# Will this change to a Trainium2 kernel pass its check?

The kernel runs 3 model parts in a row (unet, mamba780, pythia1b) on the 8 cores of one Trainium2 chip. It is written with Tile and Bass and kept as a source tree under src/, which a build step joins into one file. The check builds it, runs it in the instruction-level simulator with the race detector on, and compares the outputs with a reference. The source before the change passes.

## The change

~~~diff
--- a/src/loads.py
+++ b/src/loads.py
@@ -42,7 +42,9 @@
 def project(k):
     return 7, by_chunk(k.s.wmo, k.i["mamba780_w_o"][:, :], 3) + by_chunk(k.s.pup, k.i["pythia1b_w_up"][:, :], 8)
 def tail(k):
-    return 2, by_chunk(k.s.pk, k.i["pythia1b_w_k"][:, :], 2) + by_chunk(k.s.pv, k.i["pythia1b_w_v"][:, :], 2)
+    return 2, by_chunk(k.s.pk, k.i["pythia1b_w_k"][:, :], 2)
+def tail_out(k):
+    return 4, by_chunk(k.s.pv, k.i["pythia1b_w_v"][:, :], 2)
 def norm(k):
     return 6, cache(k.s.val, k.i["pythia1b_v_past"]) + by_chunk(k.s.po, k.i["pythia1b_w_o"][:, :], 2) + by_chunk(k.s.pdown, k.i["pythia1b_w_down"][:, :], 8)
 
--- a/src/mamba/intake.py
+++ b/src/mamba/intake.py
@@ -16,7 +16,6 @@
     mine = bass.ds(k.pid * OUT, OUT)
     nc.sync.dma_start(out=s.xres24[:], in_=k.y0d[CUT:T, mine])
     nc.sync.dma_start(out=s.xres[:], in_=k.y0d[0:T, mine].rearrange("(a p) c -> p a c", p=128))
-    nc.sync.dma_start(out=k.o[0][:, :], in_=k.y0d[:, 0:1280])
 def repeat(k):
     for n in range(2):
         for a in range(5):
--- a/src/mamba/output.py
+++ b/src/mamba/output.py
@@ -1,13 +1,14 @@
-from src.common import exchange
+from src.common import exchange, stream
 from src.common.types import OP, X
 from src.mamba.config import EPS, OUT, TAIL
 INNER = 3072
-def tail(k):
+def tail(k, loads):
     nc, s = k.nc, k.s
     with exchange.opened(k, [s.mg24all[:], s.ss24all[:]], 2) as cc:
         exchange.gather(k, cc, [(s.mg24all[:], s.mg24[:].rearrange("p n t -> p (n t)"), "R p f -> S p R f", None), (s.ss24all[:], s.ss24[:], "R p f -> S (R p) f", None)])
     done = {(k.pe, 2): [s.mg24all[:], s.ss24all[:], s.onesf[:], s.wmo[:]], (k.dve, 2): [s.y1t[:], s.r24[:], s.xres24[:], *k.whole(6, 7)], (k.pool, 1): [s.r24[:], s.mhalf[:]]}
     with k.tc.tile_critical(name="mamba_tail_out", done=done):
+        stream.issue(k, done, loads, [(k.pe, 1)])
         for c in range(24):
             m = nc.tensor.matmul(k.bank(6, TAIL, OUT), lhsT=s.mg24all[:, c // 3, TAIL * (c % 3) : TAIL * (c % 3) + TAIL], rhs=s.wmo[:, c, :], start=c == 0, stop=c == 23)
         m.then_inc(k.pe, 1)
--- a/src/pythia/heads.py
+++ b/src/pythia/heads.py
@@ -13,27 +13,28 @@
         for n in tiles:
             for c in range(CHUNKS):
                 m = t.matmul(k.bank(7, 128, B, B * n), lhsT=s.pup[:, c, 128 * n : 128 * n + 128], rhs=s.hm[:, c, :], start=c == 0, stop=c == CHUNKS - 1)
-        m.then_inc(k.pe, 1)
+        return m
     for n in range(4):
+        m = columns(n)
+    m.then_inc(k.pe, 1)
+    for n in (4, 5):
         m = columns(n)
     m.then_inc(k.pe, 1)
     t.wait_ge(k.dve, 1)
     t.matmul(k.bank(5, 128, 2 * B).rearrange("p (n b) -> p n b", b=B), lhsT=s.pswap[:], rhs=s.qkv[:, 0:4:2, :], start=True, stop=True).then_inc(k.pe, 1)
-    for n in (4, 5):
-        m = columns(n)
-    m.then_inc(k.pe, 1)
-    hidden(range(0, 4))
+    hidden(range(0, 4)).then_inc(k.pe, 1)
     t.wait_ge(k.dve, 4)
     for b in range(B):
         for e in range(2):
             m = t.matmul(k.bank(5, 128, 1, b), lhsT=s.kt[:, e, b, :], rhs=s.qb[:, e, b : b + 1], start=e == 0, stop=e == 1)
     m.then_inc(k.pe, 1)
+    hidden(range(4, 6))
     t.wait_ge(k.dve, 6)
     for e in range(2):
         t.matmul(k.bank(6, B, 1, S), lhsT=s.prod[:, e, :], rhs=s.onesf[:, 0:1], start=e == 0, stop=e == 1)
     t.wait_ge(k.dve, 7)
     t.matmul(k.bank(6, B, S), lhsT=s.st[:], rhs=s.identf[:], start=True, stop=True).then_inc(k.pe, 1)
-    hidden(range(4, 8))
+    hidden(range(6, 8)).then_inc(k.pe, 1)
     t.wait_ge(k.dve, 10)
     t.matmul(k.bank(5, 128, B), lhsT=s.pp[:, 0:S], rhs=s.ident[0:B, 0:B], start=True, stop=True)
     t.wait_ge(k.dve, 11)
@@ -53,14 +54,14 @@
         v.tensor_tensor(dst, src, s.vp[:, b0 : b0 + n].unsqueeze(2).broadcast_to([128, n, B]), OP.add).then_inc(k.dve, 1)
     v.wait_ge(k.pe, 1)
     biased(s.qkv[:, 0:4, :], 6, 0, 4, bq)
-    v.wait_ge(k.pe, 2)
+    v.wait_ge(k.pe, 3)
     v.tensor_scalar(s.rtmp[:], k.bank(5, 128, 2 * B).rearrange("p (n b) -> p n b", b=B), sin, None, OP.mult).then_inc(k.dve, 1)
     v.wait_ge(k.dve, 2)
     v.scalar_tensor_tensor(turned, turned, cos, s.rtmp[:], OP.mult, OP.add).then_inc(k.dve, 1)
     v.wait_ge(k.dve, 3)
     v.tensor_scalar(s.qb[:], s.qkv[:, 0:2, :], SCALE, None, OP.mult).then_inc(k.dve, 1)
     v.scalar_tensor_tensor(s.prod[:], s.qkv[:, 0:2, :], SCALE, s.qkv[:, 2:4, :], OP.mult, OP.mult).then_inc(k.dve, 1)
-    v.wait_ge(k.pe, 3)
+    v.wait_ge(k.pe, 2)
     biased(s.qkv[:, 4:6, :], 6, 4, 2, bq + 4)
     v.wait_ge(k.pe, 5)
     v.tensor_copy(s.st[:], k.bank(5, 128, B)).then_inc(k.dve, 1)
--- a/src/pythia/intake.py
+++ b/src/pythia/intake.py
@@ -2,6 +2,7 @@
 from src.common import exchange, stream
 from src.common.types import OP
 from src.common.vectors import COLS
+from src.common.warm import busy
 from src.pythia.config import B, EPS
 def receive(k):
     s = k.s
@@ -12,7 +13,7 @@
     nc, s = k.nc, k.s
     v = nc.vector
     used = [s.yg[:], s.lst[:], s.lmv[:], s.pn[:], s.hwa[:], s.hwm[:], s.vp[:]]
-    done = {(k.pe, 1): [s.pn[:], s.ident[:]], (k.dve, 10): [s.ha[:]], (k.dve, 14): [s.hm[:], *used, *k.whole(5)], (k.pool, 1): [s.lmv[:], s.mhalf[:]]}
+    done = {(k.pe, 1): [s.pn[:], s.ident[:], s.ones[:], *k.whole(6)], (k.dve, 10): [s.ha[:]], (k.dve, 14): [s.hm[:], *used, *k.whole(5)], (k.pool, 1): [s.lmv[:], s.mhalf[:]]}
     with k.tc.tile_critical(name="pythia_norm", done=done):
         stream.issue(k, done, loads, [(k.dve, 1)])
         for c in range(3):
@@ -27,6 +28,7 @@
         nc.gpsimd.tensor_tensor(s.lmv[:, 3:4], s.lmv[:, 2:3], s.mhalf[0:B], OP.pow).then_inc(k.pool, 1)
         v.wait_ge(k.pool, 1)
         v.tensor_scalar(s.pn[:], s.yg[:, 0:1536], s.lmv[:, 0:1], s.lmv[:, 3:4], OP.subtract, OP.mult).then_inc(k.dve, 1)
+        busy(k, 16, 6)
         nc.tensor.wait_ge(k.dve, 7)
         for c in range(12):
             m = nc.tensor.matmul(k.bank(5, 128, B, B * c), lhsT=s.pn[:, 128 * c : 128 * c + 128], rhs=s.ident[0:B, 0:B], start=True, stop=True)
--- a/src/schedule.py
+++ b/src/schedule.py
@@ -35,7 +35,7 @@
     m_in.local_moves(k)
     m_tail.tail(k, loads.tail(k))
     gates.gate(k, 0)
-    m_out.tail(k)
+    m_out.tail(k, loads.tail_out(k))
     p_in.receive(k)
     cache.turn_keys(k, 6, 12, (6, 7))
     gates.gate(k, 1)
@@ -43,6 +43,7 @@
     gates.grams(k)
 def pythia(k):
     p_in.norm(k, loads.norm(k))
+    k.nc.sync.dma_start(out=k.o[0][:, :], in_=k.y0d[:, 0:1280])
     ssd.mix(k)
     heads.heads(k)
     p_in.residual(k)
~~~

## Review

Nothing has been printed yet except the diff, which reorders the tensor-engine increments in src/pythia/heads.py and swaps vector waits 2 and 3. What are the complete orders of increments and waits in heads.py before the change, and which tiles and banks do both engines touch?

~~~text
$ cat -n src/pythia/heads.py | sed -n '1,80p'
1	from src.common.tables import ahead
2	from src.common.types import FN, OP, X
3	from src.common.vectors import COLS
4	from src.pythia.config import B, CHUNKS, S, SCALE, UP
5	def tensor_engine(k):
6	    s, t = k.s, k.nc.tensor
7	    def columns(n):
8	        w, e = (s.pq, s.pk, s.pv)[n // 2], n % 2
9	        for c in range(CHUNKS):
10	            m = t.matmul(k.bank(6, 128, B, B * n), lhsT=w[:, c, 128 * e : 128 * e + 128], rhs=s.ha[:, c, :], start=c == 0, stop=c == CHUNKS - 1)
11	        return m
12	    def hidden(tiles):
13	        for n in tiles:
14	            for c in range(CHUNKS):
15	                m = t.matmul(k.bank(7, 128, B, B * n), lhsT=s.pup[:, c, 128 * n : 128 * n + 128], rhs=s.hm[:, c, :], start=c == 0, stop=c == CHUNKS - 1)
16	        m.then_inc(k.pe, 1)
17	    for n in range(4):
18	        m = columns(n)
19	    m.then_inc(k.pe, 1)
20	    t.wait_ge(k.dve, 1)
21	    t.matmul(k.bank(5, 128, 2 * B).rearrange("p (n b) -> p n b", b=B), lhsT=s.pswap[:], rhs=s.qkv[:, 0:4:2, :], start=True, stop=True).then_inc(k.pe, 1)
22	    for n in (4, 5):
23	        m = columns(n)
24	    m.then_inc(k.pe, 1)
25	    hidden(range(0, 4))
26	    t.wait_ge(k.dve, 4)
27	    for b in range(B):
28	        for e in range(2):
29	            m = t.matmul(k.bank(5, 128, 1, b), lhsT=s.kt[:, e, b, :], rhs=s.qb[:, e, b : b + 1], start=e == 0, stop=e == 1)
30	    m.then_inc(k.pe, 1)
31	    t.wait_ge(k.dve, 6)
32	    for e in range(2):
33	        t.matmul(k.bank(6, B, 1, S), lhsT=s.prod[:, e, :], rhs=s.onesf[:, 0:1], start=e == 0, stop=e == 1)
34	    t.wait_ge(k.dve, 7)
35	    t.matmul(k.bank(6, B, S), lhsT=s.st[:], rhs=s.identf[:], start=True, stop=True).then_inc(k.pe, 1)
36	    hidden(range(4, 8))
37	    t.wait_ge(k.dve, 10)
38	    t.matmul(k.bank(5, 128, B), lhsT=s.pp[:, 0:S], rhs=s.ident[0:B, 0:B], start=True, stop=True)
39	    t.wait_ge(k.dve, 11)
40	    t.matmul(k.bank(5, 128, B, 32), lhsT=s.ones[0:B, :], rhs=s.dg[:], start=True, stop=True).then_inc(k.pe, 1)
41	    t.wait_ge(k.dve, 12)
42	    for b in range(B):
43	        for e in range(2):
44	            m = t.matmul(k.bank(6, 128, 1, B * e + b), lhsT=s.val[:, b, 128 * e : 128 * e + 128], rhs=s.ptk[:, b : b + 1], start=True, stop=True)
45	    m.then_inc(k.pe, 1)
46	def vector_engine(k):
47	    s, v = k.s, k.nc.vector
48	    bq, bu = COLS["b_q"][0], COLS["b_up"][0]
49	    cos, sin = (s.vp[:, COLS[n][0] : COLS[n][0] + 1] for n in ("cos", "sin"))
50	    turned = s.qkv[:, 0:4:2, :]
51	    def biased(dst, bank, n0, n, b0):
52	        src = k.bank(bank, 128, B * n, B * n0).rearrange("p (n b) -> p n b", b=B)
53	        v.tensor_tensor(dst, src, s.vp[:, b0 : b0 + n].unsqueeze(2).broadcast_to([128, n, B]), OP.add).then_inc(k.dve, 1)
54	    v.wait_ge(k.pe, 1)
55	    biased(s.qkv[:, 0:4, :], 6, 0, 4, bq)
56	    v.wait_ge(k.pe, 2)
57	    v.tensor_scalar(s.rtmp[:], k.bank(5, 128, 2 * B).rearrange("p (n b) -> p n b", b=B), sin, None, OP.mult).then_inc(k.dve, 1)
58	    v.wait_ge(k.dve, 2)
59	    v.scalar_tensor_tensor(turned, turned, cos, s.rtmp[:], OP.mult, OP.add).then_inc(k.dve, 1)
60	    v.wait_ge(k.dve, 3)
61	    v.tensor_scalar(s.qb[:], s.qkv[:, 0:2, :], SCALE, None, OP.mult).then_inc(k.dve, 1)
62	    v.scalar_tensor_tensor(s.prod[:], s.qkv[:, 0:2, :], SCALE, s.qkv[:, 2:4, :], OP.mult, OP.mult).then_inc(k.dve, 1)
63	    v.wait_ge(k.pe, 3)
64	    biased(s.qkv[:, 4:6, :], 6, 4, 2, bq + 4)
65	    v.wait_ge(k.pe, 5)
66	    v.tensor_copy(s.st[:], k.bank(5, 128, B)).then_inc(k.dve, 1)
67	    v.wait_ge(k.pe, 6)
68	    v.reduce_max(s.sm[:, 0:1], k.bank(6, B, S + 1), axis=X, negate=True).then_inc(k.dve, 1)
69	    v.wait_ge(k.act, 1)
70	    v.reciprocal(s.sm[:, 2:3], s.sm[:, 1:2]).then_inc(k.dve, 1)
71	    v.wait_ge(k.dve, 9)
72	    v.tensor_scalar(s.pp[:, 0 : S + 1], s.pex[:], s.sm[:, 2:3], None, OP.mult).then_inc(k.dve, 1)
73	    v.wait_ge(k.dve, 10)
74	    v.tensor_scalar(s.dg[:], s.ident[0:B, 0:B], s.pp[:, S : S + 1], None, OP.mult).then_inc(k.dve, 1)
75	    v.wait_ge(k.pe, 8)
76	    v.tensor_copy(s.ptk[:], k.bank(5, 128, B)).then_inc(k.dve, 1)
77	    v.tensor_tensor(s.mixf[:], s.qkv[:, 4:6, :], k.bank(5, 128, B, 32).unsqueeze(1).broadcast_to([128, 2, B]), OP.mult).then_inc(k.dve, 1)
78	    biased(s.up[:], 7, 0, UP, bu)
79	    v.wait_ge(k.pe, 9)
80	    v.wait_ge(k.dve, 13)
~~~

The tensor engine increments k.pe nine times in lines 17-45 and the vector waits name pe 1, 2, 3, 5, 6, 8 and 9; tiles and banks are listed. Hazards: columns 4 and 5 of bank 6 are now written beside the vector read of bank 6, and completion counts for s.pv and s.pup may be stale. What do the rest of heads.py and its completion list state?

~~~text
$ cat -n src/pythia/heads.py | sed -n '78,130p'
78	    biased(s.up[:], 7, 0, UP, bu)
79	    v.wait_ge(k.pe, 9)
80	    v.wait_ge(k.dve, 13)
81	    v.tensor_tensor(s.mixk[:], s.mixf[:], k.bank(6, 128, 2 * B).rearrange("p (e b) -> p e b", b=B), OP.add).then_inc(k.dve, 1)
82	def heads(k):
83	    nc, s = k.nc, k.s
84	    inner = [s.qkv[:], s.qb[:], s.prod[:], s.st[:], s.pp[:], s.dg[:], s.ptk[:], s.ident[:]]
85	    done = {(k.pe, 3): [s.pq[:], s.pk[:], s.pv[:], s.ha[:]], (k.pe, 7): [s.pup[:], s.hm[:]],
86	            (k.pe, 9): [s.pswap[:], s.identf[:], s.ones[:], s.onesf[:], s.kt[:], s.val[:], *inner, *k.whole(5)],
87	            (k.dve, 15): [*inner, s.vp[:], s.rtmp[:], s.sm[:], s.pex[:], s.mixf[:], s.up[:], s.mixk[:], *k.whole(5, 6, 7)],
88	            (k.act, 2): [s.hid[:], s.up[:], s.pex[:], s.sm[:], s.spare[:], s.mhalf[:]]}
89	    with k.tc.tile_critical(name="pythia_heads", done=done):
90	        tensor_engine(k)
91	        vector_engine(k)
92	        nc.scalar.wait_ge(k.dve, 8)
93	        nc.scalar.activation(s.pex[:], k.bank(6, B, S + 1), FN.Exp, bias=s.sm[:, 0:1], accum_out=s.sm[:, 1:2]).then_inc(k.act, 1)
94	        ahead(k, FN.Gelu_apprx_tanh)
95	        nc.scalar.wait_ge(k.dve, 14)
96	        nc.scalar.activation(s.hid[:], s.up[:], FN.Gelu_apprx_tanh).then_inc(k.act, 1)
~~~

The heads.py lines show the counts on pe and the bank 6 sharing, while loading of s.pv moves to stream.issue in src/mamba/output.py. Hazard: the s.pv copy may share bytes or a queue with earlier readers. Which lines of src/ define issue, by_chunk, busy, whole, bank, and use y0d, pv or the loads?

~~~text
$ grep -rnE 'def (issue|by_chunk|busy|whole|bank|cache|turn_keys|critical)\b|y0d|\bpv\b|busy\(|stream\.issue' src
src/main.py:25:    k.y0d = nc.dram_tensor("y0_rows", [512, 1536], BF)
src/mamba/intake.py:15:    nc.sync.dma_start(out=k.y0d[:, 1280:1536], in_=k.y0d[:, 0:256])
src/mamba/intake.py:17:    nc.sync.dma_start(out=s.xres24[:], in_=k.y0d[CUT:T, mine])
src/mamba/intake.py:18:    nc.sync.dma_start(out=s.xres[:], in_=k.y0d[0:T, mine].rearrange("(a p) c -> p a c", p=128))
src/mamba/intake.py:19:    nc.sync.dma_start(out=k.o[0][:, :], in_=k.y0d[:, 0:1280])
src/mamba/tail.py:13:        stream.issue(k, done, loads)
src/mamba/project.py:97:            stream.issue(k, done, loads, [(k.dve, 10)])
src/pythia/intake.py:17:        stream.issue(k, done, loads, [(k.dve, 1)])
src/pythia/plan.py:6:    ("pv", "w_pythia", 16384, (128, 16, 256), BF),
src/pythia/cache.py:1:def turn_keys(k, first, last, banks):
src/pythia/heads.py:8:        w, e = (s.pq, s.pk, s.pv)[n // 2], n % 2
src/pythia/heads.py:85:    done = {(k.pe, 3): [s.pq[:], s.pk[:], s.pv[:], s.ha[:]], (k.pe, 7): [s.pup[:], s.hm[:]],
src/common/warm.py:2:    busy(k, n, bank).then_inc(k.pe, 1)
src/common/warm.py:3:def busy(k, n, bank):
src/common/kit.py:15:    def bank(self, b, rows=128, cols=512, at=0):
src/common/kit.py:18:    def whole(self, *numbers):
src/common/stream.py:3:def issue(k, done, loads, gate=()):
src/unet/proj.py:18:                    busy(k, 12, 6)
src/unet/proj.py:51:    rows = k.y0d[:, 0:1280].rearrange("(a p) c -> p a c", p=128)
src/unet/conv.py:52:            stream.issue(k, done, loads, [(k.pe, 3)])
src/unet/conv.py:56:            busy(k, 8, 6)
src/unet/attention.py:42:            busy(k, 2, 6)
src/unet/attention.py:58:    mix(0), busy(k, 3, 6), turn(1), second(1, 0, 14), second(1, 1, 14), second(1, 2, 14), back(0), second(1, 3, 15), busy(k, 2, 6), mix(1), busy(k, 3, 6), back(1), busy(k, 6, 6)
src/unet/attention.py:100:            stream.issue(k, done, loads, [(k.pe, 3)])
src/unet/attention.py:101:            stream.issue(k, done, behind, [(k.pe, 16)])
src/unet/qkv.py:14:        stream.issue(k, done, loads, [(k.pe, 1)])
src/loads.py:11:def by_chunk(w, src, n):
src/loads.py:15:def cache(w, src):
src/loads.py:45:    return 2, by_chunk(k.s.pk, k.i["pythia1b_w_k"][:, :], 2) + by_chunk(k.s.pv, k.i["pythia1b_w_v"][:, :], 2)
~~~

The completion list of heads.py lines 85-88 keeps pe 3 for pq, pk, pv and ha, and pe 7 for pup and hm. The grep places issue in src/common/stream.py line 3 and w_pythia as the pool of pv in src/pythia/plan.py line 6. How does issue order its copies, what does its gate wait for, and what does done gain?

~~~text
$ cat -n src/common/stream.py | sed -n '1,40p'
1	SLOTS = 16
2	DEPTH = 3
3	def issue(k, done, loads, gate=()):
4	    first, units = loads
5	    for sem, value in gate:
6	        k.nc.sync.wait_ge(sem, value)
7	    for n, (tensor, dst, src) in enumerate(units):
8	        if n >= DEPTH:
9	            k.nc.sync.wait_ge(k.ring[(first + n - DEPTH) % SLOTS], 16)
10	        k.nc.sync.dma_start(out=dst, in_=src).then_inc(k.ring[(first + n) % SLOTS], 16)
11	        done[(k.ring[(first + n) % SLOTS], 16)] = [tensor[:]]
12	def together(k, done, slot, tensor, parts, queue):
13	    for dst, src in parts:
14	        queue.dma_start(out=dst, in_=src).then_inc(k.small[slot], 16)
15	    done[(k.small[slot], 16 * len(parts))] = [tensor[:]]
16	def vectors(k, name, loads, more=(0, [])):
17	    done = {}
18	    with k.tc.tile_critical(name=name, done=done):
19	        issue(k, done, more)
20	        for slot, tensor, parts in loads:
21	            together(k, done, slot, tensor, parts, k.nc.sync)
22	def start(k, x, first, weights):
23	    done = {}
24	    with k.tc.tile_critical(name="first_loads", done=done):
25	        issue(k, done, x)
26	        for slot, tensor, parts in first:
27	            together(k, done, slot, tensor, parts, k.nc.scalar)
28	        issue(k, done, weights, [(k.small[slot], 16 * len(parts))])
~~~

The same grep shows only one line of src/pythia/plan.py, with pv at 16384 in w_pythia, so sharing is not settled. Which other tiles does w_pythia or another area hold, with what offsets and sizes, and where are areas with names beginning w_ laid out?

~~~text
$ grep -rnE '"w_|w_pythia' src
src/main.py:12:    spec |= {"unet_" + n: last[2] for n in ("x", "time", "w_o")}
src/main.py:13:    spec |= {"unet_" + n: last[3] for n in ("w_c1", "w_c2")}
src/main.py:15:    spec |= {"mamba780_" + n: last[2] for n in ("w_z", "w_dt", "w_o")}
src/main.py:17:    spec |= {"pythia1b_" + n: last[2] for n in ("w_q", "w_k", "w_v", "w_up")}
src/main.py:18:    spec |= {"pythia1b_" + n: (ALL, None) for n in ("w_o", "w_down")}
src/mamba/plan.py:3:    ("wz", "w_mamba", 0, (128, 12, 384), BF),
src/mamba/plan.py:4:    ("wmo", "w_mamba", 9216, (128, 24, 192), BF),
src/mamba/plan.py:5:    ("wu", "w_mamba", 18432, (128, 12, 384), BF),
src/mamba/plan.py:6:    ("wdt", "w_mamba", 33024, (128, 12, 6), BF),
src/mamba/plan.py:7:    ("wdb", "w_mamba", 33184, (128, 12, 128), BF),
src/mamba/plan.py:11:    ("mgall2", "w_mamba", 0, (128, 8, 384), BF),
src/mamba/plan.py:13:    ("sel5", "w_unet", 15616, (26, 5, 128), BF),
src/mamba/plan.py:15:    ("bcall", "w_unet", 4096, (32, 8, 384), BF),
src/pythia/plan.py:3:    ("pdown", "w_unet", 0, (128, 8, 2048), BF),
src/pythia/plan.py:4:    ("pq", "w_pythia", 0, (128, 16, 256), BF),
src/pythia/plan.py:5:    ("pk", "w_pythia", 8192, (128, 16, 256), BF),
src/pythia/plan.py:6:    ("pv", "w_pythia", 16384, (128, 16, 256), BF),
src/pythia/plan.py:7:    ("pup", "w_pythia", 24576, (128, 16, 1024), BF),
src/pythia/plan.py:8:    ("kn", "w_unet", 18432, (128, 24, 256), BF),
src/pythia/plan.py:9:    ("po", "w_pythia", 57344, (128, 2, 2048), BF),
src/pythia/plan.py:10:    ("kt", "w_pythia", 65536, (128, 2, 24, 128), BF),
src/pythia/plan.py:11:    ("val", "w_mamba", 18432, (128, 24, 256), BF),
src/pythia/plan.py:15:    ("hwa", "w_mamba", 33184, (128, 16, 24), F32),
src/pythia/plan.py:16:    ("ha", "w_mamba", 34720, (128, 16, 24), BF),
src/pythia/plan.py:17:    ("hwm", "w_unet", 32768, (128, 16, 24), F32),
src/pythia/plan.py:20:    ("qkv", "w_mamba", 30720, (128, 6, 24), F32),
src/pythia/plan.py:21:    ("qb", "w_mamba", 31296, (128, 2, 24), BF),
src/pythia/plan.py:22:    ("rtmp", "w_mamba", 31392, (128, 2, 24), F32),
src/pythia/plan.py:23:    ("prod", "w_mamba", 31584, (128, 2, 24), F32),
src/pythia/plan.py:24:    ("st", "w_mamba", 31776, (128, 24), F32),
src/pythia/plan.py:25:    ("pex", "w_mamba", 31872, (24, 129), F32),
src/pythia/plan.py:26:    ("pp", "w_mamba", 32416, (24, 130), BF),
src/pythia/plan.py:27:    ("sm", "w_mamba", 32704, (24, 4), F32),
src/pythia/plan.py:28:    ("ptk", "w_mamba", 32736, (128, 24), BF),
src/pythia/plan.py:29:    ("dg", "w_mamba", 32800, (24, 24), BF),
src/pythia/plan.py:30:    ("mixf", "w_mamba", 32864, (128, 2, 24), F32),
src/pythia/plan.py:31:    ("mixk", "w_mamba", 33056, (128, 2, 24), BF),
src/pythia/plan.py:32:    ("hid", "w_mamba", 33152, (128, 8, 24), BF),
src/pythia/plan.py:33:    ("up", "w_pythia", 0, (128, 8, 24), F32),
src/pythia/plan.py:34:    ("part", "w_pythia", 768, (128, 384), F32),
(72 lines in all)
~~~

The earlier grep for issue and y0d shows src/mamba/intake.py line 19 copying y0d to the first output and src/loads.py lines 11 and 15 defining by_chunk and cache. Which queues do the loads use, and what do the leading numbers such as 2 and 4 of the returned pairs mean beside the other loads?

~~~text
$ cat -n src/loads.py | sed -n '1,50p'
1	def rows(src, c):
2	    return src.rearrange("(p c) n -> p c n", c=c)
3	def taps(w, src):
4	    return [(w, w[:, j], rows(src[j], 10)) for j in (1, 0, 2)]
5	def attention(k, n, own, sh):
6	    src, w = k.i["unet_w_" + n], k.s.wqkv
7	    return [(w, w[:, :, own : own + 128], rows(k.own(src[:, :], 128), 10)), (w, w[:, :, sh : sh + 64], rows(k.shared(src[:, :]), 10))]
8	def repeated(w, src, cuts):
9	    main = rows(src[0:1280], 10)
10	    return [(w, w[:, lo:hi, :], main[:, lo:hi, :]) for lo, hi in cuts] + [(w, w[:, 10:12, :], rows(src[1280:1536], 2))]
11	def by_chunk(w, src, n):
12	    chunks = src.rearrange("(c p) n -> p c n", p=128)
13	    step = chunks.shape[1] // n
14	    return [(w, w[:, step * i : step * i + step, :], chunks[:, step * i : step * i + step, :]) for i in range(n)]
15	def cache(w, src):
16	    by_position = src[:, 0].rearrange("b s e -> s b e")
17	    return [(w, w[:, b : b + 8, :], by_position[:, b : b + 8, :]) for b in (0, 8, 16)]
18	def start(k):
19	    return 0, [(k.s.xt, k.s.xt[:], k.i["unet_x"][:, :].rearrange("(a p) c -> p a c", p=128))]
20	def first(k):
21	    return 1, taps(k.s.wc1, k.i["unet_w_c1"])
22	def second(k):
23	    return 4, attention(k, "q", 0, 256)[0:1] + attention(k, "k", 128, 320)[0:1]
24	def conv0(k):
25	    return 6, taps(k.s.wc2, k.i["unet_w_c2"]) + attention(k, "q", 0, 256)[1:] + attention(k, "k", 128, 320)[1:] + attention(k, "v", 384, 512)[0:1]
26	def conv1(k):
27	    s, out = k.s, k.i["unet_w_o"]
28	    by_head = out[0:1024, :].rearrange("(r h p) n -> h p r n", h=2, p=64)
29	    return 12, (attention(k, "v", 384, 512)[1:] + [(s.wos, s.wos[:], out[1024:1280, :].rearrange("(i p) n -> p i n", p=64)), (s.wo0, s.wo0[:], by_head[0]), (s.wo1, s.wo1[:], by_head[1])]
30	                + by_chunk(k.s.pq, k.i["pythia1b_w_q"][:, :], 2))
31	def qkv(k):
32	    s, i = k.s, k.i
33	    u, half = i["mamba780_w_u"], [(0, 5), (5, 10)]
34	    low = u[:, k.low()]
35	    return 2, (repeated(s.wdt, i["mamba780_w_dt"][:, :], [(0, 10)]) + repeated(s.wu, k.own(u[:, :], 384), half)
36	               + [(s.wdb, s.wdb[:, 0:10, 96:128], rows(low[0:1280], 10)), (s.wdb, s.wdb[:, 10:12, 96:128], rows(low[1280:1536], 2))])
37	def scores(k):
38	    s, i = k.s, k.i
39	    return 10, repeated(s.wz, i["mamba780_w_z"][:, :], [(0, 5), (5, 10)])
40	def keys(k):
41	    return 13, cache(k.s.kn, k.i["pythia1b_k_past"])
42	def project(k):
43	    return 7, by_chunk(k.s.wmo, k.i["mamba780_w_o"][:, :], 3) + by_chunk(k.s.pup, k.i["pythia1b_w_up"][:, :], 8)
44	def tail(k):
45	    return 2, by_chunk(k.s.pk, k.i["pythia1b_w_k"][:, :], 2) + by_chunk(k.s.pv, k.i["pythia1b_w_v"][:, :], 2)
46	def norm(k):
47	    return 6, cache(k.s.val, k.i["pythia1b_v_past"]) + by_chunk(k.s.po, k.i["pythia1b_w_o"][:, :], 2) + by_chunk(k.s.pdown, k.i["pythia1b_w_down"][:, :], 8)
~~~

The results show issue waiting on the sync queue at its gate, adding ring slots to done, and pv at bytes 16384 of w_pythia; slots 4 and 5 stay with pv and norm starts at 6. Complete lists of w_pythia were cut at 40 lines. From the diff in src/pythia/intake.py: what precedes busy on the tensor engine, and what reads bank 6 and ones there?

~~~text
$ cat -n src/pythia/intake.py | sed -n '1,60p'
1	import concourse.bass as bass
2	from src.common import exchange, stream
3	from src.common.types import OP
4	from src.common.vectors import COLS
5	from src.pythia.config import B, EPS
6	def receive(k):
7	    s = k.s
8	    dst = s.yg[:, 0:1536].rearrange("b (r f) -> b r f", r=8)
9	    with exchange.opened(k, [dst], 1) as cc:
10	        exchange.gather(k, cc, [(dst, s.y1t[:], "R p f -> S p R f", None)])
11	def norm(k, loads):
12	    nc, s = k.nc, k.s
13	    v = nc.vector
14	    used = [s.yg[:], s.lst[:], s.lmv[:], s.pn[:], s.hwa[:], s.hwm[:], s.vp[:]]
15	    done = {(k.pe, 1): [s.pn[:], s.ident[:]], (k.dve, 10): [s.ha[:]], (k.dve, 14): [s.hm[:], *used, *k.whole(5)], (k.pool, 1): [s.lmv[:], s.mhalf[:]]}
16	    with k.tc.tile_critical(name="pythia_norm", done=done):
17	        stream.issue(k, done, loads, [(k.dve, 1)])
18	        for c in range(3):
19	            v.bn_stats(s.lst[:, c, :], s.yg[:, 512 * c : 512 * c + 512]).then_inc(k.dve, 1)
20	        v.wait_ge(k.dve, 1)
21	        v.tensor_copy(s.lst[:, 3, :], s.lst[:, 0, :]).then_inc(k.dve, 1)
22	        v.wait_ge(k.dve, 4)
23	        v.bn_aggr(s.lmv[:, 0:2], s.lst[:]).then_inc(k.dve, 1)
24	        v.wait_ge(k.dve, 5)
25	        v.tensor_scalar(s.lmv[:, 2:3], s.lmv[:, 1:2], EPS, None, OP.add).then_inc(k.dve, 1)
26	        nc.gpsimd.wait_ge(k.dve, 6)
27	        nc.gpsimd.tensor_tensor(s.lmv[:, 3:4], s.lmv[:, 2:3], s.mhalf[0:B], OP.pow).then_inc(k.pool, 1)
28	        v.wait_ge(k.pool, 1)
29	        v.tensor_scalar(s.pn[:], s.yg[:, 0:1536], s.lmv[:, 0:1], s.lmv[:, 3:4], OP.subtract, OP.mult).then_inc(k.dve, 1)
30	        nc.tensor.wait_ge(k.dve, 7)
31	        for c in range(12):
32	            m = nc.tensor.matmul(k.bank(5, 128, B, B * c), lhsT=s.pn[:, 128 * c : 128 * c + 128], rhs=s.ident[0:B, 0:B], start=True, stop=True)
33	        m.then_inc(k.pe, 1)
34	        v.wait_ge(k.pe, 1)
35	        turned = k.bank(5, 128, 12 * B).rearrange("p (c b) -> p c b", b=B)
36	        for n, (dst, hw, g, b) in enumerate(((s.ha, s.hwa, "g_a", "b_a"), (s.hm, s.hwm, "g_m", "b_m"))):
37	            g0, b0 = COLS[g][0], COLS[b][0]
38	            for lo, hi in ((0, 12), (12, 16)):
39	                v.tensor_tensor(hw[:, lo:hi, :], turned[:, 0 : hi - lo, :], s.vp[:, g0 + lo : g0 + hi].unsqueeze(2).broadcast_to([128, hi - lo, B]), OP.mult).then_inc(k.dve, 1)
40	            v.wait_ge(k.dve, 9 + 3 * n)
41	            v.tensor_tensor(dst[:], hw[:], s.vp[:, b0 : b0 + 16].unsqueeze(2).broadcast_to([128, 16, B]), OP.add).then_inc(k.dve, 1)
42	        v.tensor_copy(s.yg[:, 1536:2048], s.yg[:, 0:512]).then_inc(k.dve, 1)
43	def residual(k):
44	    nc, s = k.nc, k.s
45	    for n, name in enumerate(("b_o", "b_down")):
46	        nc.sync.dma_start(out=s.bsl[:, n, :], in_=k.i["pythia1b_" + name][:].unsqueeze(0).broadcast_to([B, 256]))
47	    nc.sync.dma_start(out=s.xsl[:], in_=s.yg[:, bass.ds(k.pid * 256, 256)])
48	    with k.tc.tile_critical(name="pythia_residual", done={(k.dve, 2): [s.xb[:], s.bsl[:], s.xsl[:]]}):
49	        nc.vector.tensor_tensor(s.xb[:], s.bsl[:, 0, :], s.bsl[:, 1, :], OP.add).then_inc(k.dve, 1)
50	        nc.vector.wait_ge(k.dve, 1)
51	        nc.vector.tensor_tensor(s.xb[:], s.xb[:], s.xsl[:], OP.add).then_inc(k.dve, 1)
~~~

The intake lines show that pe is raised once, on line 33, and waited on at line 34; busy would stand ahead of the wait at line 30, while bank 5 alone is read by the vector engine. From the busy call in the diff, whose definition an earlier result put at src/common/warm.py line 3: which operands, bank area and increments does busy use?

~~~text
$ grep -rnE . src/common/warm.py
1:def warm(k, n, bank):
2:    busy(k, n, bank).then_inc(k.pe, 1)
3:def busy(k, n, bank):
4:    for _ in range(n):
5:        m = k.nc.tensor.matmul(k.bank(bank), lhsT=k.s.ident[:], rhs=k.s.ones[:, 0:1].broadcast_to([128, 512]), start=True, stop=True)
6:    return m
~~~

The warm.py lines show that busy writes the whole of the given bank from ident and ones and raises no semaphore; the (pe, 1) entry in the changed done covers ones and bank 6. The diff inserts stream.issue with gate (pe, 1) in src/mamba/output.py: which sync work stands behind it, who raises pe, and is pe 1 free of other increments?

~~~text
$ cat -n src/mamba/output.py | sed -n '1,50p'
1	from src.common import exchange
2	from src.common.types import OP, X
3	from src.mamba.config import EPS, OUT, TAIL
4	INNER = 3072
5	def tail(k):
6	    nc, s = k.nc, k.s
7	    with exchange.opened(k, [s.mg24all[:], s.ss24all[:]], 2) as cc:
8	        exchange.gather(k, cc, [(s.mg24all[:], s.mg24[:].rearrange("p n t -> p (n t)"), "R p f -> S p R f", None), (s.ss24all[:], s.ss24[:], "R p f -> S (R p) f", None)])
9	    done = {(k.pe, 2): [s.mg24all[:], s.ss24all[:], s.onesf[:], s.wmo[:]], (k.dve, 2): [s.y1t[:], s.r24[:], s.xres24[:], *k.whole(6, 7)], (k.pool, 1): [s.r24[:], s.mhalf[:]]}
10	    with k.tc.tile_critical(name="mamba_tail_out", done=done):
11	        for c in range(24):
12	            m = nc.tensor.matmul(k.bank(6, TAIL, OUT), lhsT=s.mg24all[:, c // 3, TAIL * (c % 3) : TAIL * (c % 3) + TAIL], rhs=s.wmo[:, c, :], start=c == 0, stop=c == 23)
13	        m.then_inc(k.pe, 1)
14	        nc.tensor.matmul(k.bank(7, TAIL, 1), lhsT=s.ss24all[:], rhs=s.onesf[0:8, 0:1], start=True, stop=True).then_inc(k.pe, 1)
15	        nc.vector.wait_ge(k.pe, 2)
16	        nc.vector.tensor_scalar(s.r24[:, 0:1], k.bank(7, TAIL, 1), 1.0 / INNER, EPS, OP.mult, OP.add).then_inc(k.dve, 1)
17	        nc.gpsimd.wait_ge(k.dve, 1)
18	        nc.gpsimd.tensor_tensor(s.r24[:, 1:2], s.r24[:, 0:1], s.mhalf[0:TAIL], OP.pow).then_inc(k.pool, 1)
19	        nc.vector.wait_ge(k.pool, 1)
20	        nc.vector.scalar_tensor_tensor(s.y1t[:], k.bank(6, TAIL, OUT), s.r24[:, 1:2], s.xres24[:], OP.mult, OP.add).then_inc(k.dve, 1)
21	def everything(k):
22	    nc, s = k.nc, k.s
23	    v = nc.vector
24	    rows = [k.y1d[128 * tt : 128 * tt + 128, :] for tt in range(3)]
25	    x = [s.mgall0, s.mgall1, s.mgall2]
26	    with exchange.opened(k, rows, 3) as cc:
27	        done = {(k.pe, 3): [*(m[:] for m in x), s.wmo[:]], (k.pool, 1): [s.r2[:], s.mhalf[:]], (k.dve, 5): [s.ssall[:], s.r2[:], s.xres[:], *k.whole(0, 2, 4)]}
28	        for tt in range(3):
29	            done[(k.dve, 3 + tt)] = done.get((k.dve, 3 + tt), []) + [getattr(s, f"y1_{tt}")[:]]
30	        with k.tc.tile_critical(name="mamba_out", done=done):
31	            v.reduce_sum(s.r2[:, 0:3], s.ssall[:].rearrange("p r f -> p (r f)").rearrange("p (q t) -> p t q", t=3), axis=X).then_inc(k.dve, 1)
32	            v.wait_ge(k.dve, 1)
33	            v.tensor_scalar(s.r2[:, 0:3], s.r2[:, 0:3], 1.0 / INNER, EPS, OP.mult, OP.add).then_inc(k.dve, 1)
34	            nc.gpsimd.wait_ge(k.dve, 2)
35	            nc.gpsimd.tensor_tensor(s.r2[:, 3:6], s.r2[:, 0:3], s.mhalf[:].broadcast_to([128, 3]), OP.pow).then_inc(k.pool, 1)
36	            v.wait_ge(k.pool, 1)
37	            for tt in range(3):
38	                for c in range(24):
39	                    m = nc.tensor.matmul(k.bank(2 * tt, 128, OUT), lhsT=x[c % 3][:, c // 3, 128 * tt : 128 * tt + 128], rhs=s.wmo[:, c, :], start=c == 0, stop=c == 23)
40	                m.then_inc(k.pe, 1)
41	                v.wait_ge(k.pe, tt + 1)
42	                v.scalar_tensor_tensor(getattr(s, f"y1_{tt}")[:], k.bank(2 * tt, 128, OUT), s.r2[:, 3 + tt : 4 + tt], s.xres[:, tt, :], OP.mult, OP.add).then_inc(k.dve, 1)
43	        exchange.gather(k, cc, [(rows[tt], getattr(s, f"y1_{tt}")[:], "R p c -> S p (R c)", None) for tt in range(3)])
44	    for tt in range(3):
45	        nc.sync.dma_start(out=k.o[1][128 * tt : 128 * tt + 128, :], in_=rows[tt])
~~~

The output.py lines show pe raised at lines 13 and 14 by the tensor engine alone in mamba_tail_out, and the critical block itself issues no sync work; mamba_out lies apart. The bank 6 overlap, columns 4 and 5 written while the vector engine reads columns 0 to 3, is open. Which pages of docs speak of concurrent access to one PSUM bank?

~~~text
$ grep -rnE '(PSUM|psum|bank).*(same bank|one bank|concurren|while|collision|conflict|fatal|race|zero region|same time|another engine)|(same|one) (PSUM )?bank' docs
(library or docs, not printed)
~~~

The grep points to docs/trainium-docs/memories/02-psum.md line 206, saying that the race detector reports two engines that use the same bank and quadrant with no order between them, even at different bytes. Do lines 183-216 of 02-psum.md say whether Tile adds an order for reads by the vector engine inside a critical block?

~~~text
$ cat -n docs/trainium-docs/memories/02-psum.md | sed -n '183,216p'
(library or docs, not printed)
~~~

Line 206 of 02-psum.md says that the detector reports two engines using the same bank and quadrant with no order between them, even at different bytes; whether Tile adds order inside a critical block they did not show, and that stays open. From pv at byte 16384 in src/pythia/plan.py line 6: which complete list of w_pythia tiles could share bytes 16384-24576 with the later copy?

~~~text
$ grep -rnE '"w_pythia"' src
src/pythia/plan.py:4:    ("pq", "w_pythia", 0, (128, 16, 256), BF),
src/pythia/plan.py:5:    ("pk", "w_pythia", 8192, (128, 16, 256), BF),
src/pythia/plan.py:6:    ("pv", "w_pythia", 16384, (128, 16, 256), BF),
src/pythia/plan.py:7:    ("pup", "w_pythia", 24576, (128, 16, 1024), BF),
src/pythia/plan.py:9:    ("po", "w_pythia", 57344, (128, 2, 2048), BF),
src/pythia/plan.py:10:    ("kt", "w_pythia", 65536, (128, 2, 24, 128), BF),
src/pythia/plan.py:33:    ("up", "w_pythia", 0, (128, 8, 24), F32),
src/pythia/plan.py:34:    ("part", "w_pythia", 768, (128, 384), F32),
src/pythia/plan.py:35:    ("parts8", "w_pythia", 2304, (128, 8, 48), F32),
src/pythia/plan.py:36:    ("fsum", "w_pythia", 3840, (128, 48), F32),
src/pythia/plan.py:37:    ("xb", "w_pythia", 4064, (24, 256), F32),
src/pythia/plan.py:38:    ("bsl", "w_pythia", 5088, (24, 2, 256), BF),
src/pythia/plan.py:39:    ("xsl", "w_pythia", 6112, (24, 256), BF),
src/pythia/plan.py:40:    ("res", "w_pythia", 6624, (24, 256), BF),
src/pythia/plan.py:41:    ("out2", "w_pythia", 8192, (24, 2048), BF),
src/common/arena.py:7:    "w_pythia": (70816, 77824),
src/common/vectors.py:13:    ("vrow_t", "w_pythia", 36864, (4, 512), BF),
src/common/vectors.py:14:    ("vrow_p", "w_pythia", 38144, (80, 128), BF),
src/common/vectors.py:15:    ("vrow_g", "w_pythia", 38400, (3, 128), BF),
src/common/vectors.py:16:    ("vrow_h", "w_pythia", 38656, (6, 128), BF),
src/common/vectors.py:17:    ("dtsrc", "w_pythia", 38912, (3, 6), BF),
src/common/vectors.py:18:    ("dtrow", "w_pythia", 38944, (3, 96), BF),
src/common/vectors.py:19:    ("headsel", "w_pythia", 39168, (6, 3, 128), F32),
~~~

The list shows no other w_pythia tile in bytes 16384 to 24576: pv starts at 16384, pup at 24576, and out2 at 8192 takes 2048 BF values. Still open are the order that a critical block might add, the wait of the moved y0d copy, and areas outside w_pythia. Does the check report the unordered pair on bank 6?

## Verdict

1. In src/pythia/heads.py columns 4 and 5 move ahead of t.wait_ge(k.dve, 1). Columns 0-3 raise pe to 1, columns 4-5 to 2, the swap to 3, hidden to 4, the scores to 5; pe 6 to 9 keep their meaning, and the vector waits 3 and 2 follow the swap.
2. Before, dve 1, raised by biased(s.qkv[:, 0:4, :], 6, ...), held the tensor engine until bank 6 had been read (lines 20-24, 55). Now that read waits for pe 1 alone, while matmuls of columns 4-5 write bank 6 on the same 128 partitions with no wait on it. The bytes differ, but 02-psum.md line 206 says the detector reports two engines that use the same bank and quadrant with no order between them, even then. This risk weighs most.
3. Bank 7: hidden has its last increment at pe 7, ahead of the read behind pe 8 (lines 75-78). Closed.
4. pv: lines 4-10 and 33-41 of src/pythia/plan.py and lines 13-19 of src/common/vectors.py show no sharer within w_pythia; the gate pe 1 is raised at line 13 of src/mamba/output.py by the tensor engine. Ring slots 4 and 5 stay pv's.
5. busy writes bank 6 from ident and ones, raises nothing, and done lists ones and bank 6 at pe 1.
6. Open: the moved y0d copy, sharing between areas, and whether a critical block adds order; lines 20-35 place waits by hand, so likely not.
Outcome: likely a bank conflict reported as a data race.

Forecast: data race.

## The check

~~~text
tile_stack_unet_mamba780_pythia1b.py: 35 modules, 1558 lines
E   concourse.bass_interp.WorkerRaceCondition: Worker process crashed during simulation: 1 (exit code 1), 2 (exit code 1), 3 (exit code 1), 4 (exit code 1), 5 (exit code 1), 6 (exit code 1), 7 (exit code 1), 8 (exit code 1)
E   Worker 1 raised bass_rust.PsumBankConflict: PSUM bank conflict (core 0): DVE READ(bank6) and the earlier PE WRITE(bank6) both use PSUM bank 6, partitions 0-31, and nothing orders them: the earlier instruction is PE instruction #1288 and engine DVE is only synchronized with PE instructions through #1274. Two engines may not access one 2048-byte PSUM bank within the same 32-partition quadrant at the same time, reads included and whether or not their bytes overlap (here partitions 0-127 on PE and 0-127 on DVE): the bank is one single-ported RAM per partition and the hardware does not arbitrate. On trn2 the NEFF runs to completion and NRT reports TRAINIUM_NC_ERROR_TYPE_PSUM_COLLISION (NRT_EXEC_COMPLETED_WITH_ERR, code 1004), a colliding read can return corrupted data and a colliding Activation or DVE write is mostly dropped; measured for every pairing of a PE write, an Activation read or write and a DVE read or write in one block, clean across quadrants and across banks. Order the two with a semaphore wait, or put them on different banks. (neuron-cc's scheduler fences such pairs, in 
E   Prior Instruction I-2671 :  PE Matmult out=[dt.float32@bank6_set+96:[[512, 128], [1, 24]]] in=[dt.bfloat16@timed_kernel/ha_253_set+312:[[384, 128], [1, 24]], dt.bfloat16@timed_kernel/pv_243_set+3328:[[4096, 128], [1, 128]]] start_tensor_calc=False stop_tensor_calc=False tile_size=(128, 128) tile_position=(0, 0)  layer=timed_kernel
E   Current Instruction I-2928 : DVE TensorTensor wait:S[pe]>=133 out=[dt.float32@timed_kernel/qkv_257_set:[[144, 128], [1, 96]]] in=[dt.float32@bank6_set:[[512, 128], [1, 96]], dt.float32@timed_kernel/vp_121_set+64:[[80, 128], [1, 4], [0, 24]]] op=AluOpType.add  update:S[dve]++1 layer=timed_kernel
E   Prior WRITE AP: PhysicalAccessPattern(ap=[[512, 128], [1, 24]], offset=96, dtype=dt.float32, dynamic_ap_info=None, memref='bank6', memsetref='bank6_set', shape_register=None, bass_ap=None)
E   Current READ AP: PhysicalAccessPattern(ap=[[512, 128], [1, 96]], offset=0, dtype=dt.float32, dynamic_ap_info=None, memref='bank6', memsetref='bank6_set', shape_register=None, bass_ap=None)
E   Prior Instruction Traceback:
E     File "test_sim_stack_unet_mamba780_pythia1b.py", line 1161, in test_tile_stack_unet_mamba780_pythia1b
E       _rtest()
E     File "test_sim_stack_unet_mamba780_pythia1b.py", line 867, in test_tile_stack_unet_mamba780_pythia1b
E       _ret = tile_stack_unet_mamba780_pythia1b_kernel(tc, ins, outs)
E     File "src/main.py:27, in tile_stack_unet_mamba780_pythia1b_kernel
E       schedule__run(k)
E     File "src/schedule.py:10, in schedule__run
E       schedule__pythia(k)
E     File "src/schedule.py:48, in schedule__pythia
E       pythia_heads__heads(k)
E     File "src/pythia/heads.py:91, in pythia_heads__heads
E       pythia_heads__tensor_engine(k)
E     File "src/pythia/heads.py:21, in pythia_heads__tensor_engine
E       m = columns(n)
E     File "src/pythia/heads.py:10, in columns
E       m = t.matmul(k.bank(6, 128, pythia_config__B, pythia_config__B * n), lhsT=w[:, c, 128 * e : 128 * e + 128], rhs=s.ha[:, c, :], start=c == 0, stop=c == pythia_config__CHUNKS - 1)
E   Current Instruction Traceback:
E     File "test_sim_stack_unet_mamba780_pythia1b.py", line 1161, in test_tile_stack_unet_mamba780_pythia1b
E       _rtest()
E     File "test_sim_stack_unet_mamba780_pythia1b.py", line 867, in test_tile_stack_unet_mamba780_pythia1b
E       _ret = tile_stack_unet_mamba780_pythia1b_kernel(tc, ins, outs)
E     File "src/main.py:27, in tile_stack_unet_mamba780_pythia1b_kernel
E       schedule__run(k)
E     File "src/schedule.py:10, in schedule__run
E       schedule__pythia(k)
E     File "src/schedule.py:48, in schedule__pythia
E       pythia_heads__heads(k)
E     File "src/pythia/heads.py:92, in pythia_heads__heads
E       pythia_heads__vector_engine(k)
E     File "src/pythia/heads.py:56, in pythia_heads__vector_engine
E       biased(s.qkv[:, 0:4, :], 6, 0, 4, bq)
E     File "src/pythia/heads.py:54, in biased
E       v.tensor_tensor(dst, src, s.vp[:, b0 : b0 + n].unsqueeze(2).broadcast_to([128, n, pythia_config__B]), common_types__OP.add).then_inc(k.dve, 1)
E   (The other workers' errors are in this exception's `raised`, and on stderr.)
1 failed
~~~

## Finding the cause

The check reports a PsumBankConflict on bank 6: the vector read of line 56 against the matmul of line 10, called from line 21 with pv. A cure that keeps columns 4 and 5 early could put them on another bank, so: which banks do the files of src/ name through bank and whole?

~~~text
$ grep -rnE '(bank|whole)\(' src/pythia
src/pythia/intake.py:16:    done = {(k.pe, 1): [s.pn[:], s.ident[:], s.ones[:], *k.whole(6)], (k.dve, 10): [s.ha[:]], (k.dve, 14): [s.hm[:], *used, *k.whole(5)], (k.pool, 1): [s.lmv[:], s.mhalf[:]]}
src/pythia/intake.py:34:            m = nc.tensor.matmul(k.bank(5, 128, B, B * c), lhsT=s.pn[:, 128 * c : 128 * c + 128], rhs=s.ident[0:B, 0:B], start=True, stop=True)
src/pythia/intake.py:37:        turned = k.bank(5, 128, 12 * B).rearrange("p (c b) -> p c b", b=B)
src/pythia/output.py:8:        done = {(k.pe, 1): [s.pdown[:], s.hid[:], s.po[:], s.mixk[:]], (k.dve, 1): [s.part[:], *k.whole(7)]}
src/pythia/output.py:12:                    t.matmul(k.bank(7, 128, B, B * n), lhsT=s.pdown[:, c, 128 * n : 128 * n + 128], rhs=s.hid[:, c, :], start=n == 0 and c == 0, stop=False, skip_group_check=True)
src/pythia/output.py:15:                    m = t.matmul(k.bank(7, 128, B, B * n), lhsT=s.po[:, e, 128 * n : 128 * n + 128], rhs=s.mixk[:, e, :], start=False, stop=e == 1, skip_group_check=True)
src/pythia/output.py:18:            v.tensor_copy(s.part[:], k.bank(7, 128, 16 * B)).then_inc(k.dve, 1)
src/pythia/output.py:25:        done = {(k.pe, 1): [s.fsum[:], s.identf[:]], (k.dve, 2): [s.parts8[:], s.fsum[:], s.res[:], s.xb[:], *k.whole(5)]}
src/pythia/output.py:30:                m = t.matmul(k.bank(5, B, 128, 128 * n), lhsT=s.fsum[:, B * n : B * n + B], rhs=s.identf[:], start=True, stop=True)
src/pythia/output.py:33:            v.tensor_tensor(s.res[:], k.bank(5, B, 256), s.xb[:], OP.add).then_inc(k.dve, 1)
src/pythia/cache.py:4:    done = {(k.pe, n): [s.kn[:], s.ident[:]], (k.act, n - n // 2): [s.kt[:], *k.whole(banks[0])], (k.dve, n // 2): [s.kt[:], *k.whole(banks[1])]}
src/pythia/cache.py:11:                m = nc.tensor.matmul(k.bank(banks[i % 2], 128, 128, 128 * q), lhsT=s.kn[:, 2 * g + q // 2, 128 * (q % 2) : 128 * (q % 2) + 128], rhs=s.ident[:], start=True, stop=True)
src/pythia/cache.py:13:            src = k.bank(banks[i % 2]).rearrange("p (q e s) -> p e q s", q=2, e=2)
src/pythia/heads.py:10:            m = t.matmul(k.bank(6, 128, B, B * n), lhsT=w[:, c, 128 * e : 128 * e + 128], rhs=s.ha[:, c, :], start=c == 0, stop=c == CHUNKS - 1)
src/pythia/heads.py:15:                m = t.matmul(k.bank(7, 128, B, B * n), lhsT=s.pup[:, c, 128 * n : 128 * n + 128], rhs=s.hm[:, c, :], start=c == 0, stop=c == CHUNKS - 1)
src/pythia/heads.py:24:    t.matmul(k.bank(5, 128, 2 * B).rearrange("p (n b) -> p n b", b=B), lhsT=s.pswap[:], rhs=s.qkv[:, 0:4:2, :], start=True, stop=True).then_inc(k.pe, 1)
src/pythia/heads.py:29:            m = t.matmul(k.bank(5, 128, 1, b), lhsT=s.kt[:, e, b, :], rhs=s.qb[:, e, b : b + 1], start=e == 0, stop=e == 1)
src/pythia/heads.py:34:        t.matmul(k.bank(6, B, 1, S), lhsT=s.prod[:, e, :], rhs=s.onesf[:, 0:1], start=e == 0, stop=e == 1)
src/pythia/heads.py:36:    t.matmul(k.bank(6, B, S), lhsT=s.st[:], rhs=s.identf[:], start=True, stop=True).then_inc(k.pe, 1)
src/pythia/heads.py:39:    t.matmul(k.bank(5, 128, B), lhsT=s.pp[:, 0:S], rhs=s.ident[0:B, 0:B], start=True, stop=True)
src/pythia/heads.py:41:    t.matmul(k.bank(5, 128, B, 32), lhsT=s.ones[0:B, :], rhs=s.dg[:], start=True, stop=True).then_inc(k.pe, 1)
src/pythia/heads.py:45:            m = t.matmul(k.bank(6, 128, 1, B * e + b), lhsT=s.val[:, b, 128 * e : 128 * e + 128], rhs=s.ptk[:, b : b + 1], start=True, stop=True)
src/pythia/heads.py:53:        src = k.bank(bank, 128, B * n, B * n0).rearrange("p (n b) -> p n b", b=B)
src/pythia/heads.py:58:    v.tensor_scalar(s.rtmp[:], k.bank(5, 128, 2 * B).rearrange("p (n b) -> p n b", b=B), sin, None, OP.mult).then_inc(k.dve, 1)
src/pythia/heads.py:67:    v.tensor_copy(s.st[:], k.bank(5, 128, B)).then_inc(k.dve, 1)
src/pythia/heads.py:69:    v.reduce_max(s.sm[:, 0:1], k.bank(6, B, S + 1), axis=X, negate=True).then_inc(k.dve, 1)
src/pythia/heads.py:77:    v.tensor_copy(s.ptk[:], k.bank(5, 128, B)).then_inc(k.dve, 1)
src/pythia/heads.py:78:    v.tensor_tensor(s.mixf[:], s.qkv[:, 4:6, :], k.bank(5, 128, B, 32).unsqueeze(1).broadcast_to([128, 2, B]), OP.mult).then_inc(k.dve, 1)
src/pythia/heads.py:82:    v.tensor_tensor(s.mixk[:], s.mixf[:], k.bank(6, 128, 2 * B).rearrange("p (e b) -> p e b", b=B), OP.add).then_inc(k.dve, 1)
src/pythia/heads.py:87:            (k.pe, 9): [s.pswap[:], s.identf[:], s.ones[:], s.onesf[:], s.kt[:], s.val[:], *inner, *k.whole(5)],
src/pythia/heads.py:88:            (k.dve, 15): [*inner, s.vp[:], s.rtmp[:], s.sm[:], s.pex[:], s.mixf[:], s.up[:], s.mixk[:], *k.whole(5, 6, 7)],
src/pythia/heads.py:94:        nc.scalar.activation(s.pex[:], k.bank(6, B, S + 1), FN.Exp, bias=s.sm[:, 0:1], accum_out=s.sm[:, 1:2]).then_inc(k.act, 1)
~~~

The list for src/pythia shows banks 5, 6 and 7 in pythia and no literal use of bank 4 there; the list covers that folder alone. Bank 6 columns 4 and 5 are the offender. How does src/common/kit.py, named by the earlier grep at lines 15 and 18, form bank and whole, and is each bank a tile of its own?

~~~text
$ cat -n src/common/kit.py | sed -n '1,40p'
1	import concourse.bass as bass
2	import numpy as np
3	class Kit:
4	    def __init__(self, tc, ins, outs, s, banks):
5	        self.tc, self.nc, self.i, self.o, self.s, self.banks = tc, tc.nc, ins, outs, s, banks
6	        self.pe, self.act, self.dve, self.pool = (tc.alloc_semaphore(n) for n in ("pe", "act", "dve", "pool"))
7	        self.ring = [tc.alloc_semaphore(f"load{n}") for n in range(16)]
8	        self.small = [tc.alloc_semaphore(f"small{n}") for n in range(8)]
9	        table = np.array([[1.0 - r % 2, r % 2] for r in range(8)], np.float32)
10	        self.halves = tc.nc.inline_tensor(table, name="half_of_pair")
11	    def read_index(self):
12	        nc = self.nc
13	        self.pid = nc.s_assert_within(nc.sync.partition_id(), 0, 7)
14	        self.pair = nc.s_assert_within((self.pid >> 1) * 64 + 1024, 1024, 1216)
15	    def bank(self, b, rows=128, cols=512, at=0):
16	        tensor, first = self.banks[b]
17	        return tensor[0:rows, first + at : first + at + cols]
18	    def whole(self, *numbers):
19	        return list({id(self.banks[b][0]): self.banks[b][0][:] for b in numbers}.values())
20	    def own(self, ap, n):
21	        cut = bass.ds(self.pid * n, n)
22	        return ap[cut] if ap.ndim == 1 else ap[:, cut]
23	    def low(self):
24	        return bass.ds(self.nc.s_assert_within(self.pid * 32 + 3072, 3072, 3296), 32)
25	    def own_row(self):
26	        return bass.ds(self.pid, 1)
27	    def shared(self, ap):
28	        cut = bass.ds(self.pair, 64)
29	        return ap[cut] if ap.ndim == 1 else ap[:, cut]
~~~

Lines 15-19 of kit.py show a bank as a slice of a tensor, with an offset, and whole as the deduplicated list of those tensors, so two banks may share one tensor. Which tensor holds each bank number, and where is the banks table that Kit receives made?

~~~text
$ grep -rnE 'banks|psum' src
src/main.py:24:    k = Kit(tc, ins, outs, s, arena.banks(nc))
src/pythia/cache.py:1:def turn_keys(k, first, last, banks):
src/pythia/cache.py:4:    done = {(k.pe, n): [s.kn[:], s.ident[:]], (k.act, n - n // 2): [s.kt[:], *k.whole(banks[0])], (k.dve, n // 2): [s.kt[:], *k.whole(banks[1])]}
src/pythia/cache.py:11:                m = nc.tensor.matmul(k.bank(banks[i % 2], 128, 128, 128 * q), lhsT=s.kn[:, 2 * g + q // 2, 128 * (q % 2) : 128 * (q % 2) + 128], rhs=s.ident[:], start=True, stop=True)
src/pythia/cache.py:13:            src = k.bank(banks[i % 2]).rearrange("p (q e s) -> p e q s", q=2, e=2)
src/common/kit.py:4:    def __init__(self, tc, ins, outs, s, banks):
src/common/kit.py:5:        self.tc, self.nc, self.i, self.o, self.s, self.banks = tc, tc.nc, ins, outs, s, banks
src/common/kit.py:16:        tensor, first = self.banks[b]
src/common/kit.py:19:        return list({id(self.banks[b][0]): self.banks[b][0][:] for b in numbers}.values())
src/common/arena.py:28:def banks(nc):
src/common/arena.py:31:        pair = nc.alloc_psum_tensor(f"bank{b}", [P, 1024], F32)
src/common/arena.py:33:    return out + [(nc.alloc_psum_tensor(f"bank{b}", [P, 512], F32), 0) for b in range(4, 8)]
~~~

Lines 28-33 of src/common/arena.py give banks 4 to 7 one 512-column tensor each, so bank 4 would be a tensor apart from 5, 6 and 7. Which lines of src/mamba touch bank 4 and release it through whole?

~~~text
$ grep -rnE '(bank|whole)\(' src/mamba
src/mamba/gates.py:5:    done = {(k.pe, 1): [s.wz[:], s.xg[:]], (k.dve, 1): [s.rbc[:], *k.whole(2)], (k.act, 1): [s.gate[:], s.wtmp[:]]}
src/mamba/gates.py:8:            m = nc.tensor.matmul(k.bank(2 + n % 2, 128, T), lhsT=s.wz[:, c, 128 * n : 128 * n + 128], rhs=s.xg[:, c, :], start=i == 0, stop=i == CHUNKS - 1)
src/mamba/gates.py:11:        nc.vector.tensor_mul(s.wtmp[:], k.bank(2 + n % 2, 128, T), s.rbc[:]).then_inc(k.dve, 1)
src/mamba/gates.py:16:    with k.tc.tile_critical(name="mamba_grams", done={(k.pe, 1): [s.bcall[:]], (k.act, 1): [s.gt[:], *k.whole(0)]}):
src/mamba/gates.py:19:                m = nc.tensor.matmul(k.bank(0, 128, n, at), lhsT=s.bcall[:, q, 128 * b : 128 * b + 128], rhs=s.bcall[:, 4 + q, T - n : T], start=q == 0, stop=q == 3)
src/mamba/gates.py:22:        nc.scalar.copy(s.gt[:], k.bank(0, 128, 768)).then_inc(k.act, 1)
src/mamba/intake.py:22:            m = k.nc.tensor.matmul(k.bank(n, 128, T), lhsT=k.s.sel5[:, a, :], rhs=chunk(k.s, 2 * a + n)[0:26], start=a == 0, stop=a == 4)
src/mamba/intake.py:28:        k.nc.vector.tensor_scalar(k.s.xg[:, c, :], chunk(k.s, c) if c < 10 else k.bank(c - 10, 128, T), k.s.gamf[:, c : c + 1], None, OP.mult).then_inc(k.dve, 1)
src/mamba/intake.py:35:        k.nc.scalar.activation(k.s.sq[:, i % 4, :], chunk(k.s, c) if c < 10 else k.bank(c - 10, 128, T), FN.Square).then_inc(k.act, 1)
src/mamba/intake.py:39:        m = k.nc.tensor.matmul(k.bank(7, 128, 1, tt), lhsT=k.s.sq[:, i % 4, 128 * tt : 128 * tt + 128], rhs=k.s.ones[:, 0:1], start=i == 0 and tt == 0, stop=i == CHUNKS - 1,
src/mamba/intake.py:44:    k.nc.vector.tensor_scalar(k.s.rt[:, 0:3], k.bank(7, 128, 3), 1.0 / D, EPS, OP.mult, OP.add).then_inc(k.dve, 1)
src/mamba/intake.py:50:        m = k.nc.tensor.matmul(k.bank(3, 128, 128, 128 * tt), lhsT=k.s.rt[:, 4 + tt : 5 + tt].broadcast_to([128, 128]), rhs=k.s.identf[:], start=True, stop=True)
src/mamba/output.py:9:    done = {(k.pe, 2): [s.mg24all[:], s.ss24all[:], s.onesf[:], s.wmo[:]], (k.dve, 2): [s.y1t[:], s.r24[:], s.xres24[:], *k.whole(6, 7)], (k.pool, 1): [s.r24[:], s.mhalf[:]]}
src/mamba/output.py:13:            m = nc.tensor.matmul(k.bank(6, TAIL, OUT), lhsT=s.mg24all[:, c // 3, TAIL * (c % 3) : TAIL * (c % 3) + TAIL], rhs=s.wmo[:, c, :], start=c == 0, stop=c == 23)
src/mamba/output.py:15:        nc.tensor.matmul(k.bank(7, TAIL, 1), lhsT=s.ss24all[:], rhs=s.onesf[0:8, 0:1], start=True, stop=True).then_inc(k.pe, 1)
src/mamba/output.py:17:        nc.vector.tensor_scalar(s.r24[:, 0:1], k.bank(7, TAIL, 1), 1.0 / INNER, EPS, OP.mult, OP.add).then_inc(k.dve, 1)
src/mamba/output.py:21:        nc.vector.scalar_tensor_tensor(s.y1t[:], k.bank(6, TAIL, OUT), s.r24[:, 1:2], s.xres24[:], OP.mult, OP.add).then_inc(k.dve, 1)
src/mamba/output.py:28:        done = {(k.pe, 3): [*(m[:] for m in x), s.wmo[:]], (k.pool, 1): [s.r2[:], s.mhalf[:]], (k.dve, 5): [s.ssall[:], s.r2[:], s.xres[:], *k.whole(0, 2, 4)]}
src/mamba/output.py:40:                    m = nc.tensor.matmul(k.bank(2 * tt, 128, OUT), lhsT=x[c % 3][:, c // 3, 128 * tt : 128 * tt + 128], rhs=s.wmo[:, c, :], start=c == 0, stop=c == 23)
src/mamba/output.py:43:                v.scalar_tensor_tensor(getattr(s, f"y1_{tt}")[:], k.bank(2 * tt, 128, OUT), s.r2[:, 3 + tt : 4 + tt], s.xres[:, tt, :], OP.mult, OP.add).then_inc(k.dve, 1)
src/mamba/tail.py:10:    done = {(k.pe, 8): [*every, s.bcall[:], s.nsel[:], s.negmask[:], s.dtv[:], s.identf[:], *k.whole(0, 2, 4, 5, 6)], (k.act, 1): [s.ex24[:], *k.whole(4)],
src/mamba/tail.py:11:            (k.dve, 11): [s.mg24[:]], (k.dve, 13): [*every, s.sel[:], s.w24[:], s.gate24[:], s.skipv[:], s.vm[:], s.ss24[:], *k.whole(0, 2, 5, 6)]}
src/mamba/tail.py:16:            out = k.bank(4, 128, N, N * b).rearrange("p (h t) -> p h t", h=HEADS)
src/mamba/tail.py:21:            m = t.matmul(k.bank(6, 128, HEADS, 8 * b), lhsT=s.dtv[0:HEADS, 128 * b : 128 * b + 128], rhs=s.identf[0:HEADS, 0:HEADS], start=True, stop=True)
src/mamba/tail.py:25:                m = t.matmul(k.bank(3, 128, TAIL, TAIL * b), lhsT=s.bcall[:, q, 128 * b : 128 * b + 128], rhs=s.bcall[:, 4 + q, CUT:T], start=q == 0, stop=q == 3)
src/mamba/tail.py:29:                m = t.matmul(k.bank(b, 128, 128, 128 * n), lhsT=s.act3[:, n, 128 * b : 128 * b + 128], rhs=s.ident[:], start=True, stop=True)
src/mamba/tail.py:34:                m = t.matmul(k.bank(5, 128, TAIL, TAIL * (h // 2))[64 * (h % 2) : 64 * (h % 2) + 64], lhsT=s.vdt[:, b, 64 * h : 64 * h + 64], rhs=s.m24[:, b, h, :], start=b == 0, stop=b == 2)
src/mamba/tail.py:38:            m = t.matmul(k.bank(6, 1, TAIL, 32), lhsT=s.ones[:, 0:1], rhs=s.q24[:, n, :], start=n == 0, stop=n == 2)
src/mamba/tail.py:41:        a.activation(s.ex24[:], k.bank(4, 128, 3 * N), FN.Exp).then_inc(k.act, 1)
src/mamba/tail.py:44:        v.tensor_copy(s.dtt[:], k.bank(6, 128, 24).rearrange("p (b h) -> p b h", h=8)[:, :, 0:HEADS]).then_inc(k.dve, 1)
src/mamba/tail.py:46:        v.tensor_copy(s.g24[:], k.bank(3, 128, 3 * TAIL)).then_inc(k.dve, 1)
src/mamba/tail.py:50:            v.tensor_tensor(s.vdt[:, b, :].rearrange("p (h e) -> p h e", h=HEADS), k.bank(b, 128, T).rearrange("p (h e) -> p h e", h=HEADS),
src/mamba/tail.py:58:        v.tensor_tensor(s.w24[:], s.w24[:], k.bank(5, 128, 3 * TAIL).rearrange("p (n t) -> p n t", n=3), OP.add).then_inc(k.dve, 1)
src/mamba/tail.py:65:        v.tensor_copy(s.ss24[:], k.bank(6, 1, TAIL, 32)).then_inc(k.dve, 1)
src/mamba/project.py:22:        return t.matmul(k.bank(BANK[n], 128, T), lhsT=s.wu[:, c, 128 * n : 128 * n + 128], rhs=s.xg[:, c, :], start=i == 0, stop=i == CHUNKS - 1)
src/mamba/project.py:26:            m = t.matmul(k.bank(CONV[n], 128, T), lhsT=s.dtap[:, n, j, :], rhs=s.u[:, n, UH - 3 + j : UH - 3 + j + T], start=j == 0, stop=j == 3)
src/mamba/project.py:32:        last = [tile(0, c, i), tile(1, c, i), t.matmul(k.bank(6, 128, T), lhsT=s.wdb[:, c, :], rhs=s.xg[:, c, :], start=i == 0, stop=i == CHUNKS - 1)]
src/mamba/project.py:46:        m = t.matmul(k.bank(1, 32, T), lhsT=s.btap[LOW, j, :], rhs=s.ub[LOW, UH - 3 + j : UH - 3 + j + T], start=j == 0, stop=j == 3)
src/mamba/project.py:53:            m = t.matmul(k.bank(5, 128, TAIL, TAIL * n), lhsT=s.wz[:, c, 128 * n : 128 * n + 128], rhs=s.xg[:, c, CUT:T], start=i == 0, stop=i == CHUNKS - 1)
src/mamba/project.py:62:    v.tensor_mul(s.ub[LOW, UH : UH + T], k.bank(6, 128, T)[LOW], s.rbc[LOW]).then_inc(k.dve, 1)
(58 lines in all)
~~~

The list was cut at 40 of 58 lines and has not reached the file behind ssd.mix, which the diff's context sets directly before heads.heads. Bank 4 is last used before that by tail.py and afterwards by output.py in what was read. Which banks does the ssd file use, and where does it release them?

~~~text
$ grep -rnE '(bank|whole)\(|tile_critical|^def |BANK' src/mamba/ssd.py
8:def tensor_engine(k):
14:            out = k.bank(2 * (h % 2), 128, n, at)
17:            m = t.matmul(k.bank(2 * (h % 2), 128, 128, at), lhsT=s.ident[:], rhs=s.negmask[:], start=False, stop=True)
22:            m = t.matmul(k.bank(4 + h // 2 % 2, 128, n, T - n)[64 * (h % 2) : 64 * (h % 2) + 64], lhsT=s.vdt[:, b, 64 * h : 64 * h + 64], rhs=s.mm[:, h % 2, at : at + n],
28:            m = t.matmul(k.bank(6, 128, 1, 3 * a + tt), lhsT=s.msq[:, 128 * tt : 128 * tt + 128], rhs=s.ones[:, 0:1], start=True, stop=True)
31:def scalar_engine(k):
37:        a.activation(s.dx[:, h % 2, :], k.bank(2 * (h % 2), 128, 768), FN.Exp).then_inc(k.act, 1)
44:def vector_engine(k):
55:        v.scalar_tensor_tensor(s.wtmp[:], s.act3[:, n, :], s.skipv[:, n : n + 1], k.bank(4 + n % 2, 128, T), OP.mult, OP.add).then_inc(k.dve, 1)
62:    v.tensor_copy(s.ssrow[:], k.bank(6, 128, 9)).then_inc(k.dve, 1)
63:def mix(k):
69:        done = {(k.pe, 15): [*inner, s.sel[:], s.nsel[:], s.parts[:], s.ident[:], s.negmask[:], s.vdt[:], s.ones[:]], (k.act, 9): [*inner, *k.whole(0, 2)],
70:                (k.dve, 16): [*inner, s.gt[:], s.act3[:], s.skipv[:], s.gate[:], s.vm[:], s.ssrow[:], *k.whole(4, 5, 6)]}
73:        with k.tc.tile_critical(name="mamba_mix", done=done):
~~~

The ssd lines show mix using bank 4 beside 5 and 6 and releasing all three at (dve, 16), so heads would take bank 4 from the same count as banks 5 and 6. From the diff's src/schedule.py hunk: what runs after heads, and does bank 4's later user, everything in src/mamba/output.py, follow it?

~~~text
$ cat -n src/schedule.py | sed -n '1,70p'
1	from src import loads
2	from src.common import consts, stream, vectors
3	from src.mamba import gates, intake as m_in, output as m_out, project as m_pr, ssd, steps, tail as m_tail
4	from src.pythia import cache, heads, intake as p_in, output as p_out
5	from src.unet import attention as u_at, conv, intake as u_in, proj, qkv as u_qkv
6	def run(k):
7	    with k.tc.manual_schedule():
8	        unet(k)
9	        mamba(k)
10	        pythia(k)
11	def unet(k):
12	    stream.start(k, loads.start(k), vectors.residues(k), loads.first(k))
13	    consts.first(k)
14	    consts.second(k)
15	    k.read_index()
16	    stream.vectors(k, "unet_biases", vectors.heads(k), loads.second(k))
17	    u_in.intake(k)
18	    conv.first(k, loads.conv0(k), consts.third)
19	    stream.vectors(k, "mamba_vectors", vectors.mamba(k))
20	    vectors.turn_heads(k)
21	    conv.second(k, loads.conv1(k))
22	    stream.vectors(k, "pythia_vectors", vectors.pythia(k))
23	    u_qkv.project(k, loads.qkv(k))
24	    u_at.attend(k, loads.scores(k), loads.keys(k))
25	    vectors.turn_mamba(k)
26	    steps.prepare(k)
27	    vectors.turn_pythia(k)
28	    m_in.prepare(k)
29	    proj.output(k)
30	    m_pr.taps(k)
31	    cache.turn_keys(k, 0, 6, (6, 7))
32	def mamba(k):
33	    proj.send_rows(k)
34	    m_pr.project(k, loads.project(k))
35	    m_in.local_moves(k)
36	    m_tail.tail(k, loads.tail(k))
37	    gates.gate(k, 0)
38	    m_out.tail(k, loads.tail_out(k))
39	    p_in.receive(k)
40	    cache.turn_keys(k, 6, 12, (6, 7))
41	    gates.gate(k, 1)
42	    gates.gate(k, 2)
43	    gates.grams(k)
44	def pythia(k):
45	    p_in.norm(k, loads.norm(k))
46	    k.nc.sync.dma_start(out=k.o[0][:, :], in_=k.y0d[:, 0:1280])
47	    ssd.mix(k)
48	    heads.heads(k)
49	    p_in.residual(k)
50	    m_out.everything(k)
51	    p_out.down(k)
52	    p_out.finish(k)
~~~

The schedule lines show heads following ssd.mix, and everything, which also uses bank 4, following heads and residual. Bank 4 has a tensor of its own and heads names no use of it; its last vector read would raise dve to 6. Does the check pass with columns 4 and 5 on bank 4 and that bank released at dve 6?

PsumBankConflict on bank 6: the vector read of biased(s.qkv[:, 0:4, :], 6, ...) at line 56 of src/pythia/heads.py waits for pe 1, which columns 0-3 raise. The change moved columns 4 and 5 (lines 20-21, pv, offset 96 in bank 6) from behind t.wait_ge(k.dve, 1) to ahead of it. Their matmuls follow the increment that releases the read, so nothing orders the two; disjoint columns do not help, since the detector judges bank and quadrant. src/common/arena.py line 33 gives bank 4 a separate tensor. ssd.mix releases it at its dve 16 with banks 5 and 6. Putting columns 4 and 5 there keeps them early. Their read is the sixth dve increment of heads, after the wait for pe 2.

~~~diff
--- a/src/pythia/heads.py
+++ b/src/pythia/heads.py
@@ -7,7 +7,7 @@
     def columns(n):
         w, e = (s.pq, s.pk, s.pv)[n // 2], n % 2
         for c in range(CHUNKS):
-            m = t.matmul(k.bank(6, 128, B, B * n), lhsT=w[:, c, 128 * e : 128 * e + 128], rhs=s.ha[:, c, :], start=c == 0, stop=c == CHUNKS - 1)
+            m = t.matmul(k.bank(6 if n < 4 else 4, 128, B, B * n), lhsT=w[:, c, 128 * e : 128 * e + 128], rhs=s.ha[:, c, :], start=c == 0, stop=c == CHUNKS - 1)
         return m
     def hidden(tiles):
         for n in tiles:
@@ -62,7 +62,7 @@
     v.tensor_scalar(s.qb[:], s.qkv[:, 0:2, :], SCALE, None, OP.mult).then_inc(k.dve, 1)
     v.scalar_tensor_tensor(s.prod[:], s.qkv[:, 0:2, :], SCALE, s.qkv[:, 2:4, :], OP.mult, OP.mult).then_inc(k.dve, 1)
     v.wait_ge(k.pe, 2)
-    biased(s.qkv[:, 4:6, :], 6, 4, 2, bq + 4)
+    biased(s.qkv[:, 4:6, :], 4, 4, 2, bq + 4)
     v.wait_ge(k.pe, 5)
     v.tensor_copy(s.st[:], k.bank(5, 128, B)).then_inc(k.dve, 1)
     v.wait_ge(k.pe, 6)
@@ -83,7 +83,7 @@
 def heads(k):
     nc, s = k.nc, k.s
     inner = [s.qkv[:], s.qb[:], s.prod[:], s.st[:], s.pp[:], s.dg[:], s.ptk[:], s.ident[:]]
-    done = {(k.pe, 3): [s.pq[:], s.pk[:], s.pv[:], s.ha[:]], (k.pe, 7): [s.pup[:], s.hm[:]],
+    done = {(k.pe, 3): [s.pq[:], s.pk[:], s.pv[:], s.ha[:]], (k.pe, 7): [s.pup[:], s.hm[:]], (k.dve, 6): k.whole(4),
             (k.pe, 9): [s.pswap[:], s.identf[:], s.ones[:], s.onesf[:], s.kt[:], s.val[:], *inner, *k.whole(5)],
             (k.dve, 15): [*inner, s.vp[:], s.rtmp[:], s.sm[:], s.pex[:], s.mixf[:], s.up[:], s.mixk[:], *k.whole(5, 6, 7)],
             (k.act, 2): [s.hid[:], s.up[:], s.pex[:], s.sm[:], s.spare[:], s.mhalf[:]]}
~~~

The check likely passes: the read of columns 0 to 3 on bank 6 no longer meets a matmul on that bank, and bank 4 is written before pe 2 and read behind it. The y0d copy moved in src/schedule.py and sharing between areas were not closed by lines read and could still fail.

~~~text
tile_stack_unet_mamba780_pythia1b.py: 35 modules, 1558 lines
Relative error of output 0 in the simulator: 3.061e-03
Relative error of output 1 in the simulator: 4.607e-03
Relative error of output 2 in the simulator: 5.397e-03
1 passed
~~~

The fix was run again with one part left out at a time (lines of the changed kernel):
- src/pythia/heads.py:10: needed; without it: E   concourse.bass_interp.WorkerRaceCondition: Worker process crashed during simulation: 1 (exit code 1), 2 (exit code 1), 3 (exit code 1), 4 (exit code 1), 5 (exit code 1), 6 (exit code 1), 7 (exit c
- src/pythia/heads.py:65: needed; without it: E   AssertionError: relative error 2.640660e-02 > 2e-2 in output 2
- src/pythia/heads.py:86: not needed, the check passes without it.

What is left of the fix, which passes:

~~~diff
--- a/src/pythia/heads.py
+++ b/src/pythia/heads.py
@@ -7,7 +7,7 @@
     def columns(n):
         w, e = (s.pq, s.pk, s.pv)[n // 2], n % 2
         for c in range(CHUNKS):
-            m = t.matmul(k.bank(6, 128, B, B * n), lhsT=w[:, c, 128 * e : 128 * e + 128], rhs=s.ha[:, c, :], start=c == 0, stop=c == CHUNKS - 1)
+            m = t.matmul(k.bank(6 if n < 4 else 4, 128, B, B * n), lhsT=w[:, c, 128 * e : 128 * e + 128], rhs=s.ha[:, c, :], start=c == 0, stop=c == CHUNKS - 1)
         return m
     def hidden(tiles):
         for n in tiles:
@@ -62,7 +62,7 @@
     v.tensor_scalar(s.qb[:], s.qkv[:, 0:2, :], SCALE, None, OP.mult).then_inc(k.dve, 1)
     v.scalar_tensor_tensor(s.prod[:], s.qkv[:, 0:2, :], SCALE, s.qkv[:, 2:4, :], OP.mult, OP.mult).then_inc(k.dve, 1)
     v.wait_ge(k.pe, 2)
-    biased(s.qkv[:, 4:6, :], 6, 4, 2, bq + 4)
+    biased(s.qkv[:, 4:6, :], 4, 4, 2, bq + 4)
     v.wait_ge(k.pe, 5)
     v.tensor_copy(s.st[:], k.bank(5, 128, B)).then_inc(k.dve, 1)
     v.wait_ge(k.pe, 6)
~~~

## Why

In src/pythia/heads.py the change moved columns(4) and columns(5), the matmuls that read pv, ahead of the tensor engine's wait for dve 1. That wait had held them until the vector engine had read column groups 0 to 3 from bank 6. In the changed kernel the read waits for pe 1, raised by those groups, and nothing orders it against the later matmuls. The check raised PsumBankConflict, naming that read (offset 0, 96 columns) and a pv matmul (offset 96, 24 columns). With groups 4 and 5 on bank 4, still early, the check passed; with line 10 alone put back, WorkerRaceCondition returned.

In these runs, tensor-engine writes to bank 6 unordered with the vector engine's read of its other columns failed, while the dve 1 wait, or bank 4 for the early groups, held.

Read before the verdict: src/pythia/heads.py:1-80, src/pythia/heads.py:78-130, src/common/stream.py:1-40, src/loads.py:1-50, src/pythia/intake.py:1-60, src/mamba/output.py:1-50, docs/trainium-docs/memories/02-psum.md:183-216.
